# Will this change to a Trainium2 kernel pass its check?

The kernel runs 3 model parts in a row (whispe, codegen350, persimmon) on the 8 cores of one Trainium2 chip. It is written with Tile and Bass and kept as a source tree under src/, which a build step joins into one file. The check builds it, runs it in the instruction-level simulator with the race detector on, and compares the outputs with a reference. The source before the change passes.

## The change

~~~diff
--- a/src/common/banks.py
+++ b/src/common/banks.py
@@ -9,7 +9,7 @@
     "w.up": (2, 2), "w.down": (2, 4, 0, 2), "w.total": (0, 0), "w.down_trail": (2, 4),
     "c.turn": 2, "c.project": 3, "c.swap": 3, "c.values": 5,
     "c.up": (0, 2), "c.attend": {"s": (4, 5), "st": (4, 5), "av": 6, "row": 6},
-    "c.down": (4, 2, 0, 2), "c.total": (0, 6),
+    "c.down": (4, 2, 0, 2), "c.total": (0, 0),
     "p.turn": 4, "p.up": 0, "p.down": (4, 6, 0, 2), "p.total": (4, 6),
 }
 class Banks:
--- a/src/common/ffn.py
+++ b/src/common/ffn.py
@@ -16,17 +16,20 @@
         for first in range(0, self.hid.shape[1], group):
             ps = [k.banks.f32(f"{self.name}{i}", self.bank + first // per + i) for i in range(group // per)]
             at = [ps[i // per][:, 0, n * (i % per) : n * (i % per + 1)] for i in range(group)]
-            for kb in range(blocks):
-                if self.before and first == 0:
+            order = [(kb, i) for kb in range(blocks) for i in range(group)]
+            if first:
+                order = [(kb, i) for i in range(group) for kb in range(blocks)]
+            for kb, i in order:
+                if self.before and first == 0 and i == 0:
                     self.before(kb)
-                for i, m in enumerate(range(first, first + group)):
-                    k.nc.tensor.matmul(
-                        at[i], lhsT=self.w[:, kb, PARTS * m : PARTS * (m + 1)], rhs=h[:, :, kb, :],
-                        start=kb == 0 and i % per == 0, stop=kb == blocks - 1, skip_group_check=per > 1,
-                    )
-                    if kb == blocks - 1 and i % per == per - 1:
-                        self.ready += [(m - d, at[i - d]) for d in reversed(range(per))]
-                    yield
+                m = first + i
+                k.nc.tensor.matmul(
+                    at[i], lhsT=self.w[:, kb, PARTS * m : PARTS * (m + 1)], rhs=h[:, :, kb, :],
+                    start=kb == 0 and i % per == 0, stop=kb == blocks - 1, skip_group_check=per > 1,
+                )
+                if kb == blocks - 1 and i % per == per - 1:
+                    self.ready += [(m - d, at[i - d]) for d in reversed(range(per))]
+                yield
     def step(self, count):
         for _ in range(count):
             next(self.products, None)
--- a/src/persimmon/ffn_up.py
+++ b/src/persimmon/ffn_up.py
@@ -9,18 +9,21 @@
 def run(k):
     nc, z, split = k.nc, hidden(k, "e.h1", 32), "p (s j t) -> p s j t"
     relu, hid = k.take("p.relu"), [k.take(f"p.hid{i}") for i in range(2)]
-    for first in range(0, 8, 4):
-        ps = [k.banks.f32("p_up", PLAN["p.up"] + first // 2 + i) for i in range(2)]
-        at = [ps[i // 2][:, 0, 256 * (i % 2) : 256 * (i % 2 + 1)] for i in range(4)]
+    def product(ps, kb, m):
+        k.live["p.arrived"] = nc.tensor.matmul(
+            ps[:, 0, 256 * (m % 2) : 256 * (m % 2 + 1)], lhsT=block(k, 0, kb)[:, PARTS * m : PARTS * (m + 1)],
+            rhs=z[:, :, kb, :], start=kb == 0 and m % 2 == 0, stop=kb == 7, skip_group_check=True,
+        )
+    def square(ps, m):
+        pre, r = ps[:, 0, 256 * (m % 2) : 256 * (m % 2 + 1)], relu[:, m % 2, :].rearrange(split, s=8, t=SLICE)
+        nc.scalar.activation(out=r, in_=pre.rearrange(split, s=8, t=SLICE), func=ACT.Relu, bias=k["p.bias"][:, m : m + 1])
+        own = hid[m // 4][:, m % 4, :].rearrange("p (j s t) -> p s j t", s=8, t=SLICE)
+        nc.vector.tensor_tensor(out=own, in0=r, in1=r, op=ALU.mult)
+    for tiles in (range(4), range(4, 6), range(6, 8)):
+        ps = {m: k.banks.f32("p_up", PLAN["p.up"] + m // 2) for m in tiles[::2]}
         for kb in range(8):
-            for i in range(4):
-                m = first + i
-                k.live["p.arrived"] = nc.tensor.matmul(
-                    at[i], lhsT=block(k, 0, kb)[:, PARTS * m : PARTS * (m + 1)], rhs=z[:, :, kb, :],
-                    start=kb == 0 and i % 2 == 0, stop=kb == 7, skip_group_check=True,
-                )
-        for i in range(4):
-            m, r = first + i, relu[:, i % 2, :].rearrange(split, s=8, t=SLICE)
-            nc.scalar.activation(out=r, in_=at[i].rearrange(split, s=8, t=SLICE), func=ACT.Relu, bias=k["p.bias"][:, m : m + 1])
-            nc.vector.tensor_tensor(out=hid[m // 4][:, m % 4, :].rearrange("p (j s t) -> p s j t", s=8, t=SLICE), in0=r, in1=r, op=ALU.mult)
+            for m in tiles:
+                product(ps[m - m % 2], kb, m)
+        for m in tiles:
+            square(ps[m - m % 2], m)
 
--- a/src/schedule.py
+++ b/src/schedule.py
@@ -148,13 +148,13 @@
     p_fold.weights(k, (1,))
     add_constant()
     p_up.run(k)
+    w_hand.to_output(k, w.TRAIL, TRAIL, k["p.arrived"])
+    c_hand.to_output(k, c.LEAD, C_LEAD, k["p.arrived"])
+    p_down.run(k)
+    p_finish.run(k, 0)
     c_hand.total(k, c.TRAIL, C_TRAIL, PLAN["c.total"][1])
     c_hand.store(k, c.TRAIL)
     c_hand.to_rank0(k, c.TRAIL)
-    w_hand.to_output(k, w.TRAIL, TRAIL, k["p.arrived"])
-    c_hand.to_output(k, c.LEAD, C_LEAD, k["p.arrived"])
     c_hand.to_output(k, c.TRAIL, C_TRAIL)
-    p_down.run(k)
-    for half in range(2):
-        p_finish.run(k, half)
+    p_finish.run(k, 1)
 
~~~

## Review

The change moves c_hand.total and its bank, reorders FFN products, and splits the p_up passes. In which order do the phases stand in src/schedule.py?

~~~text
$ cat -n src/schedule.py | sed -n '1,80p'
1	from src.codegen350 import attend as c_attend
2	from src.codegen350 import config as c
3	from src.codegen350 import down as c_down
4	from src.codegen350 import ffn_up as c_up
5	from src.codegen350 import hand_over as c_hand
6	from src.codegen350 import norm_in as c_norm
7	from src.codegen350 import plan as c_plan
8	from src.codegen350 import qkv as c_qkv
9	from src.codegen350 import rotary as c_rotary
10	from src.common import landing
11	from src.common.banks import PLAN
12	from src.common.norms import EXP_SET
13	from src.common.transpose import warm
14	from src.persimmon import down as p_down
15	from src.persimmon import ffn_up as p_up
16	from src.persimmon import finish as p_finish
17	from src.persimmon import fold as p_fold
18	from src.persimmon import norm_in as p_norm
19	from src.persimmon import plan as p_plan
20	from src.whispe import attend as w_attend
21	from src.whispe import config as w
22	from src.whispe import ffn_down as w_down
23	from src.whispe import ffn_up as w_up
24	from src.whispe import hand_over as w_hand
25	from src.whispe import norm_in as w_norm
26	from src.whispe import out_proj as w_out
27	from src.whispe import plan as w_plan
28	from src.whispe import qkv as w_qkv
29	STAGES = (
30	    "start", "w.norm", "w.qkv", "w.attend", "w.out", "w.up", "w.down", "w.hand", "c.norm", "w.late", "c.qkv", 
31	    "c.attend", "c.up", "c.down", "w.last", "c.hand", "p.norm", "c.late", "p.up", "p.down", "p.finish", "end",
32	)
33	LEAD, TRAIL = range(4), range(4, 6)
34	C_LEAD, C_TRAIL = range(2, 4), range(2)
35	def shards():
36	    return {**w_plan.SHARDS, **c_plan.SHARDS, **p_plan.SHARDS}
37	def buffers(tables):
38	    weights = [*w_plan.WEIGHTS, *c_plan.WEIGHTS, *p_plan.WEIGHTS]
39	    return [*tables, *landing.BUFFERS, *weights, *w_plan.WORK, *c_plan.WORK, *p_plan.WORK]
40	def load(k):
41	    group = []
42	    w_norm.load(k)
43	    for one in (w_qkv.load, w_out.load, w_hand.load, c_norm.load, c_hand.load, p_finish.load):
44	        one(k, group)
45	    k.nc.scalar.preload_act_table_set(EXP_SET)
46	    k.stream.run(w_plan.LOADS[:3])
47	    k.stream.small(k.nc.sync, group)
48	    k.stream.run(w_plan.LOADS[3:] + c_plan.LOADS)
49	    for one in (w_up.load, c_up.load, p_up.load):
50	        one(k)
51	    w_attend.prepare(k)
52	    k.take_rows("w.xl", w.MINE)
53	    k.consts.late()
54	def nothing():
55	    pass
56	def run(k):
57	    w_norm.run(k, w_qkv.Projections(k).step)
58	    k.stream.run(p_plan.UP_LOADS)
59	    k.local_rows(k["w.xl"], k.ins["whispe_x"], w.TILES)
60	    c_rotary.load(k)
61	    p_norm.load(k)
62	    w_attend.run(k)
63	    k.consts.selectors()
64	    c_rotary.tables(k)
65	    p_norm.widen(k)
66	    w_out.prepare(k)
67	    k.fold = p_fold.Fold(k, PLAN["p.row"])
68	    warm(k, PLAN["w.warm"], 3)
69	    k.fold.step(4)
70	    first_feed_forward(k)
71	    third_layer(k, second_layer(k))
72	def first_feed_forward(k):
73	    fold, (out_lead, out_trail), (turn_lead, turn_trail) = k.fold, PLAN["w.out"], PLAN["w.turn2"]
74	    w_out.project(k, w.LEAD, out_lead)
75	    fold.step(10)
76	    w_out.measure(k, w.LEAD)
77	    w_out.send(k, w.LEAD, turn_lead, "e.h0", "w.hl0")
78	    w_out.keep(k, w.LEAD)
79	    w_out.project(k, w.TRAIL, out_trail)
80	    fold.step(10)
~~~

Which calls stand before and after the moved total, to_output, p_down and p_finish lines?

~~~text
$ cat -n src/schedule.py | sed -n '81,160p'
81	    w_out.measure(k, w.TRAIL)
82	    lead, trail = (w_up.start(k, *x) for x in ((w.LEAD, "e.h0", PLAN["w.up"][0], 2), (w.TRAIL, "e.h1", PLAN["w.up"][1], 4)))
83	    lead.step(16)
84	    lead.store()
85	    lead.step(8)
86	    w_out.send(k, w.TRAIL, turn_trail, "e.h1", "w.hl1", shared=False)
87	    lead.run()
88	    k.stream.run_behind(p_plan.DOWN_LOADS[:2], k["w.arrived0"])
89	    w_out.keep(k, w.TRAIL)
90	    w_down.run(k, LEAD, PLAN["w.down"])
91	    for j in LEAD:
92	        w_down.send(k, j)
93	    trail.step(32)
94	    k.take("p.scaled")
95	    p_fold.weights(k, range(2, 6))
96	    trail.store()
97	    k.nc.scalar.preload_act_table_set(EXP_SET)
98	    k.take_rows("w.y", w.MINE)
99	    w_hand.total(k, w.LEAD, LEAD, PLAN["w.total"][0])
100	    c_norm.norm(k)
101	    w_down.run(k, TRAIL, PLAN["w.down_trail"])
102	    c_norm.send(k, PLAN["c.turn"])
103	def second_layer(k):
104	    fold = k.fold
105	    p_fold.weights(k, (6, 7, 0))
106	    w_hand.store(k, w.LEAD)
107	    c_attend.prepare(k)
108	    k.take_rows("c.y", c.MINE.stop)
109	    fold.step(8)
110	    add_constant = fold.turn()
111	    warm(k, PLAN["w.warm"], 12)
112	    c_qkv.project(k, PLAN["c.project"])
113	    k.stream.run_behind(p_plan.DOWN_LOADS[2:], k["c.arrived"])
114	    for j in TRAIL:
115	        w_down.send(k, j, k["c.arrived"])
116	    w_hand.to_rank0(k, w.LEAD)
117	    w_hand.to_output(k, w.LEAD, LEAD)
118	    lead, trail = (c_up.start(k, rows, bank) for rows, bank in zip((c.LEAD, c.TRAIL), PLAN["c.up"]))
119	    lead.step(4)
120	    c_qkv.turns(k, PLAN["c.swap"], lambda: lead.step(10))
121	    c_qkv.values(k, PLAN["c.values"])
122	    c_attend.maxima(k, 1, lambda: lead.step(4))
123	    c_attend.max_row(k, 1, nothing)
124	    c_attend.weights(k, 1, lambda: trail.step(3))
125	    c_attend.values(k, 1)
126	    trail.step(32)
127	    lead.store()
128	    trail.store()
129	    k.nc.scalar.preload_act_table_set(EXP_SET)
130	    c_attend.maxima(k, 0, nothing)
131	    c_down.run(k, 2)
132	    c_attend.max_row(k, 0, nothing)
133	    c_attend.weights(k, 0, nothing)
134	    c_down.run(k, 3)
135	    c_attend.values(k, 0)
136	    w_hand.total(k, w.TRAIL, TRAIL, PLAN["w.total"][1])
137	    w_hand.store(k, w.TRAIL)
138	    w_hand.to_rank0(k, w.TRAIL)
139	    c_hand.total(k, c.LEAD, C_LEAD, PLAN["c.total"][0])
140	    return add_constant
141	def third_layer(k, add_constant):
142	    p_norm.norm(k)
143	    c_down.run(k, 0)
144	    p_norm.send(k, PLAN["p.turn"])
145	    c_down.run(k, 1)
146	    c_hand.store(k, c.LEAD)
147	    c_hand.to_rank0(k, c.LEAD)
148	    p_fold.weights(k, (1,))
149	    add_constant()
150	    p_up.run(k)
151	    c_hand.total(k, c.TRAIL, C_TRAIL, PLAN["c.total"][1])
152	    c_hand.store(k, c.TRAIL)
153	    c_hand.to_rank0(k, c.TRAIL)
154	    w_hand.to_output(k, w.TRAIL, TRAIL, k["p.arrived"])
155	    c_hand.to_output(k, c.LEAD, C_LEAD, k["p.arrived"])
156	    c_hand.to_output(k, c.TRAIL, C_TRAIL)
157	    p_down.run(k)
158	    for half in range(2):
159	        p_finish.run(k, half)
~~~

How does the Banks class of src/common/banks.py turn a bank number in PLAN into a PSUM tile?

~~~text
$ cat -n src/common/banks.py | sed -n '1,60p'
1	from src.common.types import BF16, F32, PARTS
2	BANK = 2048
3	WIDE = 512
4	PLAN = {
5	    "w.turn": (4, 5, 6, 7), "w.k": 0, "w.q": 2, "w.v": (6, 7),
6	    "w.attend": {"s": (0, 2), "st": (4, 5), "av": 6, "row": 7},
7	    "w.angle": 6, "w.warm": 5, "p.row": 6,
8	    "w.out": (2, 0), "w.turn2": (4, 2),
9	    "w.up": (2, 2), "w.down": (2, 4, 0, 2), "w.total": (0, 0), "w.down_trail": (2, 4),
10	    "c.turn": 2, "c.project": 3, "c.swap": 3, "c.values": 5,
11	    "c.up": (0, 2), "c.attend": {"s": (4, 5), "st": (4, 5), "av": 6, "row": 6},
12	    "c.down": (4, 2, 0, 2), "c.total": (0, 6),
13	    "p.turn": 4, "p.up": 0, "p.down": (4, 6, 0, 2), "p.total": (4, 6),
14	}
15	class Banks:
16	    def __init__(self, pool):
17	        self.pool = pool
18	    def f32(self, name, bank, count=1, parts=PARTS):
19	        assert 0 <= bank and bank + count <= 8
20	        return self.pool.tile([parts, count, WIDE], F32, offset=bank * BANK, name=name)
21	    def pair(self, name, bank):
22	        return [self.f32(f"{name}{n}", bank + n) for n in range(2)]
23	    def bf16(self, name, bank, shape):
24	        return self.pool.tile(list(shape), BF16, offset=bank * BANK, name=name)
~~~

src/schedule.py line 151 calls c_hand.total, which the change moves behind p_down. What do src/codegen350/hand_over.py total, store, to_rank0 and to_output read and write?

~~~text
$ cat -n src/codegen350/hand_over.py | sed -n '1,80p'
1	from src.common.finish import collect, copy_rows, reduce_rows
2	from src.common.finish import store as store_rows
3	from src.common.landing import partial
4	from src.common.params import row
5	def load(k, group):
6	    row(k, "c.bdn", k.ins["codegen350_b_down"], group)
7	def total(k, rows, tiles, bank):
8	    k.live[f"c.total{rows.start}"] = pair = k.banks.pair("c_sum", bank)
9	    reduce_rows(k, pair, [(j, partial(k, "e.got", 1024 * j, 1024)) for j in tiles], rows, "c.bdn", (k["w.y"],))
10	def store(k, rows):
11	    copy_rows(k, k["c.y"], k[f"c.total{rows.start}"], rows)
12	def to_rank0(k, rows):
13	    collect(k, k[f"e.c{rows.start}"], k["c.y"][rows, :])
14	def to_output(k, rows, tiles, after=None):
15	    store_rows(k, k[f"e.c{rows.start}"], k.outs[1], tiles.start, len(tiles), after)
~~~

src/schedule.py lines 157-159 call p_down and p_finish. What does src/persimmon/down.py issue, with which banks and sends?

~~~text
$ cat -n src/persimmon/down.py | sed -n '1,80p'
1	from src.common.banks import PLAN
2	from src.common.finish import send_partial
3	from src.persimmon.config import FIRST_COLUMN, TILES
4	TURNS = [(j, half) for half in range(2) for j in range(TILES)]
5	def run(k):
6	    jobs = []
7	    for turn, (j, half) in enumerate(TURNS):
8	        cols = slice(1024 * half, 1024 * (half + 1))
9	        pairs = [(k[f"p.hid{m // 4}"][:, m % 4, :], k[f"p.wdn{m // 2}"][:, m % 2, cols]) for m in range(8)]
10	        jobs.append((PLAN["p.down"][turn], pairs, j, k.take(f"p.part{turn}")))
11	    k.pipeline.run("p_down", [k["p.hid0"], k["p.hid1"], *(k[f"p.wdn{i}"] for i in range(4))], jobs)
12	    for turn in range(len(TURNS)):
13	        at = FIRST_COLUMN + 1024 * turn
14	        send_partial(k, k["e.got"][:, at : at + 1024], k[f"p.part{turn}"][:])
~~~

The change splits the two p_finish.run halves around the c_hand calls. What does src/persimmon/finish.py read and write in each half?

~~~text
$ cat -n src/persimmon/finish.py | sed -n '1,80p'
1	from src.common.banks import PLAN
2	from src.common.finish import collect, copy_rows, reduce_rows, store
3	from src.common.landing import partial
4	from src.common.params import row
5	from src.persimmon.config import FIRST, FIRST_COLUMN, ROWS, TILES
6	def load(k, group):
7	    row(k, "p.bdn", k.ins["persimmon_b_down"], group)
8	def run(k, half):
9	    y = k.live.get("p.y") or k.take("p.y")
10	    cols, pair = slice(1024 * half, 1024 * (half + 1)), k.banks.pair("p_sum", PLAN["p.total"][half])
11	    parts = [(FIRST + i, partial(k, "e.got", FIRST_COLUMN + 1024 * (TILES * half + i), 1024)) for i in range(TILES)]
12	    reduce_rows(k, pair, parts, ROWS, "p.bdn", (k["c.y"],), cols.start)
13	    copy_rows(k, y[:, cols], pair, ROWS)
14	    collect(k, k[f"e.p{half}"], y[ROWS, cols])
15	    store(k, k[f"e.p{half}"], k.outs[2][:, cols], 0, TILES, last=half == 1)
~~~

hand_over.py lines 7-15 take e.got, w.y, c.y and the c_sum pair; down.py sends to e.got. How do reduce_rows, copy_rows, collect, store and send_partial work in src/common/finish.py?

~~~text
$ cat -n src/common/finish.py | sed -n '1,30p'
1	from src.common.banks import WIDE
2	from src.common.order import behind
3	from src.common.params import add_row
4	from src.common.types import SLICE
5	ROW = 2048
6	def send_partial(k, got, part, after=None):
7	    k.exchange.scatter(got, part, "R (S t) c -> S (R t) c", after)
8	def reduce_rows(k, pair, parts, rows, bias, residuals, at=0):
9	    nc, sel, last = k.nc, k.consts.select, len(parts) - 1
10	    halves = [(slice(512 * n, 512 * (n + 1)), ps[rows, 0, :]) for n, ps in enumerate(pair)]
11	    for wide, out in halves:
12	        add_row(k, out, bias, slice(at + wide.start, at + wide.stop), start=True, stop=False)
13	        for one in residuals:
14	            nc.tensor.matmul(out, lhsT=k.consts.ident[:, rows], rhs=one[:, wide], start=False, stop=False)
15	    for i, (j, got) in enumerate(parts):
16	        for wide, out in halves:
17	            nc.tensor.matmul(out, lhsT=sel[:, j, rows], rhs=got[:, wide], start=False, stop=i == last)
18	def collect(k, box, rows):
19	    k.exchange.gather(box[:, :, :], rows, "R p c -> S R p c")
20	def copy_rows(k, out, pair, rows):
21	    k.nc.vector.tensor_copy(out=out[rows, :WIDE], in_=pair[0][rows, 0, :])
22	    k.nc.scalar.copy(out=out[rows, WIDE:], in_=pair[1][rows, 0, :])
23	def store(k, box, out, first, tiles, after=None, last=False):
24	    view = out.rearrange("(j r t) c -> j t r c", r=8, t=SLICE)
25	    for i in range(tiles):
26	        rows = box[:, i * SLICE : (i + 1) * SLICE, :].rearrange("r t c -> t r c")
27	        queue = (k.nc.sync, k.nc.scalar)[i % 2 if last else 0]
28	        dma = queue.dma_start(out=view[first + i], in_=rows, max_dma_last_dim=ROW)
29	        if after is not None:
30	            behind(k, dma, after, "keeps the queues free for an exchange")
~~~

finish.py lines 13-14 read all partitions of the residual c.y, and moved lines put p_finish half 0 before c_hand.store for TRAIL. Which rows are MINE, TRAIL, LEAD, ROWS?

~~~text
$ grep -rnE 'c\.y|MINE|ROWS|LEAD =|TRAIL =|LEAD, |FIRST|TILES' src
src/main.py:9:from src.common.params import ROWS_SHAPE
src/main.py:21:    Buffer("k.rows", ROWS_SHAPE, BF16, "start", "end"),
src/schedule.py:33:LEAD, TRAIL = range(4), range(4, 6)
src/schedule.py:34:C_LEAD, C_TRAIL = range(2, 4), range(2)
src/schedule.py:52:    k.take_rows("w.xl", w.MINE)
src/schedule.py:59:    k.local_rows(k["w.xl"], k.ins["whispe_x"], w.TILES)
src/schedule.py:74:    w_out.project(k, w.LEAD, out_lead)
src/schedule.py:77:    w_out.send(k, w.LEAD, turn_lead, "e.h0", "w.hl0")
src/schedule.py:82:    lead, trail = (w_up.start(k, *x) for x in ((w.LEAD, "e.h0", PLAN["w.up"][0], 2), (w.TRAIL, "e.h1", PLAN["w.up"][1], 4)))
src/schedule.py:90:    w_down.run(k, LEAD, PLAN["w.down"])
src/schedule.py:98:    k.take_rows("w.y", w.MINE)
src/schedule.py:99:    w_hand.total(k, w.LEAD, LEAD, PLAN["w.total"][0])
src/schedule.py:108:    k.take_rows("c.y", c.MINE.stop)
src/schedule.py:117:    w_hand.to_output(k, w.LEAD, LEAD)
src/schedule.py:118:    lead, trail = (c_up.start(k, rows, bank) for rows, bank in zip((c.LEAD, c.TRAIL), PLAN["c.up"]))
src/schedule.py:139:    c_hand.total(k, c.LEAD, C_LEAD, PLAN["c.total"][0])
src/schedule.py:155:    c_hand.to_output(k, c.LEAD, C_LEAD, k["p.arrived"])
src/common/params.py:2:ROWS = {
src/common/params.py:5:ROWS_SHAPE = (65, 2048)
src/common/params.py:19:    p, at = ROWS[name]
src/common/params.py:23:    p, at = ROWS[name]
src/whispe/config.py:2:TILES = TOKENS // 128
src/whispe/config.py:4:LEAD = slice(0, 64)
src/whispe/config.py:5:TRAIL = slice(64, 96)
src/whispe/config.py:6:MINE = 96
src/whispe/norm_in.py:6:from src.whispe.config import TILES
src/whispe/norm_in.py:12:    for i in range(TILES):
src/whispe/out_proj.py:6:from src.whispe.config import MINE
src/whispe/out_proj.py:14:        k.take_rows(name, MINE)
src/whispe/attend.py:6:from src.whispe.config import LEAD, TOKENS, TRAIL
src/persimmon/down.py:3:from src.persimmon.config import FIRST_COLUMN, TILES
src/persimmon/down.py:4:TURNS = [(j, half) for half in range(2) for j in range(TILES)]
src/persimmon/down.py:13:        at = FIRST_COLUMN + 1024 * turn
src/persimmon/config.py:2:TILES = TOKENS // 128
src/persimmon/config.py:3:FIRST = 2
src/persimmon/config.py:6:FIRST_COLUMN = 2048
src/persimmon/config.py:7:ROWS = slice(32, 64)
src/persimmon/norm_in.py:5:from src.persimmon.config import ROWS
src/persimmon/norm_in.py:14:    RowNorm(k, k[f"c.total{ROWS.start}"], ROWS).write(k.take("p.z"))
src/persimmon/norm_in.py:17:    turn_rows(k, "p_turn", bank, own, k["p.z"], ROWS, lambda half: k.exchange.gather_blocks(to, own[:], half))
(62 lines in all)
~~~

A select of ROWS 32 to 64 still reads the whole rhs. Which rows are MINE, LEAD and TRAIL in src/codegen350/config.py?

~~~text
$ cat -n src/codegen350/config.py | sed -n '1,7p'
1	TOKENS = 512
2	TILES = TOKENS // 128
3	MINE = slice(0, 64)
4	LEAD = slice(32, 64)
5	TRAIL = slice(0, 32)
6	HIDDEN = 512
7	ROTARY = 16
~~~

Where is c.y named in src/, so that its writers before p_finish are complete?

~~~text
$ grep -rnE '"c\.y"|p\.scaled|c\.total|w\.y' src
src/schedule.py:94:    k.take("p.scaled")
src/schedule.py:98:    k.take_rows("w.y", w.MINE)
src/schedule.py:108:    k.take_rows("c.y", c.MINE.stop)
src/schedule.py:139:    c_hand.total(k, c.LEAD, C_LEAD, PLAN["c.total"][0])
src/schedule.py:151:    c_hand.total(k, c.TRAIL, C_TRAIL, PLAN["c.total"][1])
src/common/banks.py:12:    "c.down": (4, 2, 0, 2), "c.total": (0, 6),
src/whispe/hand_over.py:12:    copy_rows(k, k["w.y"], k[f"w.total{rows.start}"], rows)
src/whispe/hand_over.py:14:    collect(k, k[f"e.w{rows.start}"], k["w.y"][rows, :])
src/whispe/plan.py:34:    Buffer("w.y", (128, 1024), BF16, "w.hand", "c.late"),
src/persimmon/norm_in.py:14:    RowNorm(k, k[f"c.total{ROWS.start}"], ROWS).write(k.take("p.z"))
src/persimmon/plan.py:13:    Buffer("p.scaled", (128, 2, 1024), BF16, "w.up", "c.hand"),
src/persimmon/fold.py:36:    one, two, part = block(k, 0, fb), block(k, 1, fb), k["p.scaled"]
src/persimmon/finish.py:12:    reduce_rows(k, pair, parts, ROWS, "p.bdn", (k["c.y"],), cols.start)
src/codegen350/hand_over.py:8:    k.live[f"c.total{rows.start}"] = pair = k.banks.pair("c_sum", bank)
src/codegen350/hand_over.py:9:    reduce_rows(k, pair, [(j, partial(k, "e.got", 1024 * j, 1024)) for j in tiles], rows, "c.bdn", (k["w.y"],))
src/codegen350/hand_over.py:11:    copy_rows(k, k["c.y"], k[f"c.total{rows.start}"], rows)
src/codegen350/hand_over.py:13:    collect(k, k[f"e.c{rows.start}"], k["c.y"][rows, :])
src/codegen350/plan.py:33:    Buffer("c.y", (128, 1024), BF16, "w.late", "p.finish"),
~~~

In which places of lib/concourse is an uninitialised read check described?

~~~text
$ grep -rnE 'uninitialized|uninitialised' lib/concourse
(library or docs, not printed)
~~~

bass_interp_rust.pyi line 453 was listed as holding the check switch. What do the adjoining lines say of that switch and its default?

~~~text
$ cat -n lib/concourse/bass_interp_rust.pyi | sed -n '446,472p'
(library or docs, not printed)
~~~

The stub lines 461-463 say that, by default, a read of unwritten bytes or of another tensor's bytes raises. The lines give no build-time refusal. Does p_finish half 0, which reads c.y before its rows 0 to 32 are stored, end the changed kernel?

## Verdict

1. The change puts p_down.run and p_finish.run(k, 0) before c_hand.total and c_hand.store for c.TRAIL, which is rows 0 to 32.
2. Heaviest risk: persimmon/finish.py line 12 passes all of c.y as residual. common/finish.py line 14 reads every partition of it; the identity selects only output rows 32 to 64.
3. The grep for "c.y" shows its sources of data: the memset of rows 64 up (schedule.py 108) and copy_rows (hand_over.py 11), for LEAD rows 32 to 64 and TRAIL rows 0 to 32. Formerly both stores preceded p_finish. Now the TRAIL store follows half 0, so it cannot supply the bytes that half 0 reads. Rows 0 to 32 are unwritten through c.y. bass_interp_rust.pyi 461-463 says such a read raises by default.
4. e.got: TRAIL reads columns 0 to 2047, p_down lands from 2048 (FIRST_COLUMN), so they are disjoint.
5. PSUM: c.total in banks 0-1 follows p_down turn 2, in program order in one pool.
6. Up keeps the before(kb) order for first 0. p_up keeps the start on each bank's first matmul.

Forecast: bad read.

## The check

~~~text
tile_stack_whispe_codegen350_persimmon.py: 43 modules, 1362 lines
E   concourse.bass_interp.WorkerFailure: Worker process crashed during simulation: 1 (exit code 1), 2 (exit code 1), 3 (exit code 1), 4 (exit code 1), 5 (exit code 1), 6 (exit code 1), 7 (exit code 1), 8 (exit code 1)
E   Worker 1 raised RuntimeError: Attempt to read data for sbuf tensor c_y_1227 (id: 110) accessed memory that's potentially conflicting with
E     - w_p_223 (debug: Some(OpDebugInfo(OpDebugInfoData { op_name: None, tensorizer_id: None, filename: Some("tile_stack_whispe_codegen350_persimmon.py"), lineno: Some(45), bass_funcname: Some("common_arena__Arena.take"), kernel_name: Some("test_tile_stack_whispe_codegen350_persimmon:timed_kernel"), 
E    [len(self.mem_ids) = 144]
E   caused by RuntimeError: in instruction I-1885: OpDebugInfo(OpDebugInfoData { op_name: None, tensorizer_id: None, filename: Some("tile_stack_whispe_codegen350_persimmon.py"), lineno: Some(495), bass_funcname: Some("common_finish__reduce_rows"), kernel_name: Some("test_tile_stack_whispe_codegen350_persimmon:timed_kernel"), 
E   (The other workers' errors are in this exception's `raised`, and on stderr.)
1 failed
~~~

## Finding the cause

The check names c_y as read over bytes last written by w_p, in reduce_rows, which matches the unwritten rows 0 to 32 of c.y at p_finish half 0. This patch is to find out whether zeros in those rows are enough.

p_finish.run(k, 0) passes k["c.y"] as residual (persimmon/finish.py line 12), and common/finish.py line 14 multiplies ident[:, 32:64] with every partition of c.y. The change puts this half before c_hand.store(k, c.TRAIL), the writer of rows 0 to 32. Until then only take_rows (schedule.py line 108, rows 64 up) and the LEAD store (rows 32 to 64) have written c.y, so rows 0 to 32 still hold w.p. The identity gives those rows weight zero for the outputs 32 to 64, so finite zeros there leave the result unchanged. The memset is widened to the whole tile, still one instruction, and the new order of the phases is kept.

~~~diff
--- a/src/schedule.py
+++ b/src/schedule.py
@@ -105,7 +105,7 @@
     p_fold.weights(k, (6, 7, 0))
     w_hand.store(k, w.LEAD)
     c_attend.prepare(k)
-    k.take_rows("c.y", c.MINE.stop)
+    k.take_rows("c.y", 0)
     fold.step(8)
     add_constant = fold.turn()
     warm(k, PLAN["w.warm"], 12)
~~~

The check likely passes. Every row of c.y is written through c.y before p_finish half 0 reads it, the LEAD and TRAIL stores overwrite their rows later in program order, and the zero rows add nothing to outputs 32 to 64. Bank and landing accesses were found disjoint or ordered.

~~~text
tile_stack_whispe_codegen350_persimmon.py: 43 modules, 1362 lines
Relative error of output 0 in the simulator: 3.462e-03
Relative error of output 1 in the simulator: 4.902e-03
Relative error of output 2 in the simulator: 5.746e-03
1 passed
~~~

## Why

In the changed src/schedule.py, p_finish.run(k, 0) stands before c_hand.store(k, c.TRAIL). It passes the whole tile c.y as residual, and reduce_rows in src/common/finish.py selects output rows 32 to 64 with ident[:, rows] while its rhs spans every partition. Rows 0 to 32 of c.y had no write yet: take_rows zeroed rows 64 up, and the LEAD store filled rows 32 to 64. The check stopped in reduce_rows, naming c_y against w_p. With take_rows("c.y", 0), which zeroes the whole tile, and the new order kept, the check passed.

In these runs, the residual matmul of p_finish read all partitions of c.y though it used rows 32 to 64: it failed where rows 0 to 32 were unwritten, and held where the TRAIL store or a zero fill came first.

Read before the verdict: src/schedule.py:1-80, src/schedule.py:81-160, src/common/banks.py:1-60, src/codegen350/hand_over.py:1-80, src/persimmon/down.py:1-80, src/persimmon/finish.py:1-80, src/common/finish.py:1-30, src/codegen350/config.py:1-7, lib/concourse/bass_interp_rust.pyi:446-472.
